# Will this change to a Trainium2 kernel pass its check?

The kernel runs 3 model parts in a row (gptneo, difft, gpt2xl) on the 8 cores of one Trainium2 chip. It is written with Tile and Bass and kept as a source tree under src/, which a build step joins into one file. The check builds it, runs it in the instruction-level simulator with the race detector on, and compares the outputs with a reference. The source before the change passes.

## The change

~~~diff
--- a/src/common/arena.py
+++ b/src/common/arena.py
@@ -22,16 +22,18 @@
         bisect.insort(placed, (at, at + size, born, dies))
         out[name] = at
     return out, max((p[1] for p in placed), default=0)
-def pack(rows, limit=0, tries=80):
+def pack(rows, limit=0, tries=400):
     rng = random.Random(1)
-    weight = {n: (d - b + 1) * size for n, (size, b, d) in rows.items()}
-    best = None
-    for i in range(tries):
-        names = sorted(rows, key=lambda n: (-weight[n] * (rng.uniform(0.3, 1.0) if i else 1.0), n))
-        got = place(rows, names)
-        best = got if best is None or got[1] < best[1] else best
+    names = sorted(rows, key=lambda n: (-(rows[n][2] - rows[n][1] + 1) * rows[n][0], n))
+    best = place(rows, names)
+    for _ in range(tries):
         if best[1] <= limit:
             break
+        got = place(rows, names)
+        best = got if got[1] < best[1] else best
+        top = max(names, key=lambda n: got[0][n] + rows[n][0])
+        at = names.index(top)
+        names.insert(rng.randrange(at) if at else 0, names.pop(at))
     return best
 def spans(order):
     first, last = {"start": -1, "end": len(order)}, {"start": -1, "end": len(order)}
--- a/src/common/ctx.py
+++ b/src/common/ctx.py
@@ -1,4 +1,5 @@
 from src.common.world import ACT, ALU
+LAST = {}
 class Ctx:
     def __init__(self, tc, ins, outs, arena):
         self.tc, self.nc, self.ins, self.outs, self.arena = tc, tc.nc, ins, outs, arena
@@ -21,5 +22,5 @@
         return nc.vector.tensor_scalar(out=out, in0=in_, scalar1=scale, scalar2=bias, op0=ALU.mult, op1=ALU.add)
 def chain(nc, out, pairs, first=True, last=True):
     for i, (lhsT, rhs) in enumerate(pairs):
-        nc.tensor.matmul(out, lhsT=lhsT, rhs=rhs, start=first and i == 0, stop=last and i == len(pairs) - 1)
+        LAST["pe"] = nc.tensor.matmul(out, lhsT=lhsT, rhs=rhs, start=first and i == 0, stop=last and i == len(pairs) - 1)
 
--- a/src/common/partial.py
+++ b/src/common/partial.py
@@ -10,7 +10,7 @@
     return out
 def shaped(ps, act):
     return ps if act.ndim == 2 else ps.rearrange("p (r o) -> p r o", r=act.shape[1])
-def run(k, chunk, w, acts, tiles, name, pieces, on="aav"):
+def run(k, chunk, w, acts, tiles, name, pieces, on="a"):
     nc, a = k.nc, k.arena
     n = chunk.tokens
     per = tiles // pieces
--- a/src/common/rows.py
+++ b/src/common/rows.py
@@ -9,11 +9,13 @@
         for i in range(n):
             nc.tensor.transpose(ps[:, i * 128 : (i + 1) * 128], y[:, :, m0 + i], a.get("ident")[:])
         k.evac(rows[:, m0 * 128 : (m0 + n) * 128], ps, on="a")
-        yield
+        if m0 + n < tiles:
+            yield
 def to_output(k, chunk, rows, out, stream):
     nc = k.nc
     width = rows.shape[1]
     whole = nc.dram_tensor(f"{chunk.name}_whole", [chunk.tokens, width], BF16)
     rows_to_root(k, whole[:, :], rows, stream, chunk.blocks)
+    yield
     nc.sync.dma_start(out=out[chunk.span, :], in_=whole[:, :])
 
--- a/src/common/stream.py
+++ b/src/common/stream.py
@@ -1,3 +1,5 @@
+from concourse import mybir
+from src.common.ctx import LAST
 RING = 16
 DESCRIPTOR = 1024
 class Weight:
@@ -12,28 +14,35 @@
 class Ring:
     def __init__(self, tc, name, count=RING):
         self.tc, self.sems, self.turn = tc, [tc.alloc_semaphore(f"{name}{i}") for i in range(count)], 0
-    def send(self, tiles, transfers):
+    def send(self, tiles, transfers, cap=DESCRIPTOR, after=None):
         sem = self.sems[self.turn % len(self.sems)]
         self.turn += 1
-        with self.tc.tile_critical(done={(sem, 16 * len(transfers)): tiles}):
+        with self.tc.tile_critical(done={(sem, 16 * len(transfers)): tiles}) as section:
             for engine, out, src in transfers:
-                engine.dma_start(out=out, in_=src, max_dma_last_dim=DESCRIPTOR).then_inc(sem, 16)
+                engine.dma_start(out=out, in_=src, max_dma_last_dim=cap).then_inc(sem, 16)
+        if after is not None:
+            wait = mybir.DependencyInfo(mybir.DependencyClass.Sync, mybir.DependencyReason.DATA)
+            self.tc.add_manual_dep(section, after.ins.name, wait, reason="a load that starts no earlier, to leave the DMA engines to the exchanges")
 class Stream:
     def __init__(self, k):
         self.k, self.lists, self.ring, self.weights = k, {}, Ring(k.tc, "load"), {}
-    def add(self, name, *sources):
-        self.lists[name] = sources
+    def add(self, name, *sources, turned=False, cap=DESCRIPTOR):
+        self.lists[name] = sources, turned, cap
     def issue(self, name):
         nc, a = self.k.nc, self.k.arena
         tiles, at, each = [], 0, None
+        sources, turned, cap = self.lists.pop(name)
         while f"{name}.{len(tiles)}" in a.table:
             piece = f"{name}.{len(tiles)}"
             tile, (p, kt, _) = a.new(piece), a.table[piece][0]
             each = each or kt
             transfers, col = [], 0
-            for src in self.lists[name]:
+            for src in sources:
                 cols = slice(col, col + src.shape[1])
                 col = cols.stop
+                if turned:
+                    transfers.append((nc.sync, tile[:, :, cols], src.rearrange("(p k) c -> p k c", p=p)[:, at : at + kt, :]))
+                    continue
                 full = min(kt, src.shape[0] // p - at)
                 step = full if src.shape[1] * 2 <= DESCRIPTOR else 1
                 for i in range(0, full, step or 1):
@@ -42,9 +51,8 @@
                 if full < kt:
                     rest = src.shape[0] - (at + full) * p
                     transfers.append((nc.sync, tile[:rest, full, cols], src[(at + full) * p :, :]))
-            self.ring.send([tile], transfers)
+            self.ring.send([tile], transfers, cap, LAST.get("pe"))
             tiles.append(tile)
             at += kt
         self.weights[name] = Weight(tiles, each)
-        del self.lists[name]
 
--- a/src/common/vectors.py
+++ b/src/common/vectors.py
@@ -1,23 +1,22 @@
 from src.common.world import BF16, F32
-ROWS = 3
+ROWS = 2
 TILES = {f"vec_rows{i}": ([128, 128], BF16, "start", "vec.turn") for i in range(ROWS)} | {f"vec_cols{i}": ([128, 128], F32, "start", "end") for i in range(ROWS)}
 class Vectors:
     def __init__(self, k):
         self.k, self.at = k, {}
-    def load(self, ring, tile, sources):
+    def load(self, tile, sources):
         k = self.k
-        rows, r, transfers = k.arena.new(f"vec_rows{tile}"), 0, []
+        rows, r, dma = k.arena.new(f"vec_rows{tile}"), 0, k.nc.gpsimd.dma_start
         k.nc.gpsimd.memset(rows[:], 0.0)
         for name, src in sources.items():
             full, rest = divmod(src.shape[0], 128)
             n = full + (rest > 0)
             self.at[name] = (tile, r, n)
-            transfers.append((k.nc.scalar, rows[r : r + full, :], src[: full * 128].rearrange("(k p) -> k p", p=128)))
+            dma(out=rows[r : r + full, :], in_=src[: full * 128].rearrange("(k p) -> k p", p=128))
             if rest:
-                transfers.append((k.nc.scalar, rows[r + full : r + n, :rest], src[full * 128 :].rearrange("(p k) -> k p", k=1)))
+                dma(out=rows[r + full : r + n, :rest], in_=src[full * 128 :].rearrange("(p k) -> k p", k=1))
             r += n
         assert r <= 128
-        ring.send([rows], transfers)
     def turn(self, tile):
         k = self.k
         ps = k.arena.bank("tp", [128, 128], BF16)
--- a/src/difft/finish.py
+++ b/src/difft/finish.py
@@ -5,10 +5,9 @@
     n = chunk.name
     y = a.new(f"{n}_y")
     yield from total.add_parts(k, f"{n}2", KT, PIECES[letter], a.get(f"{n}_x1"), y)
-    yield
     r = a.new(f"{n}_rows")
     yield from rows.to_rows(k, y[:], r[:], KT)
     if after:
         after(r)
-    rows.to_output(k, chunk, r[:], k.outs[1], n)
+    yield from rows.to_output(k, chunk, r[:], k.outs[1], n)
 
--- a/src/difft/plan.py
+++ b/src/difft/plan.py
@@ -16,7 +16,7 @@
     "d_cos": ([128, 4, 48], BF16, "d.const", every("qkv")),
     "d_sin": ([128, 4, 48], BF16, "d.const", every("qkv")),
     "d_h": ([128, KT, 128], BF16, "dA.qkv", every("qkv"), 2),
-    "d_rope": ([128, 2, 384], F32, "dA.qkv", every("qkv"), 2),
+    "d_rope": ([128, 2, 384], F32, "dA.qkv", every("qkv")),
     "d_qk": ([128, 2 * PAIR, DQ], BF16, "dA.qkv", every("qkv"), 2),
     "d_qT": ([DQ, PAIR, 512], BF16, "dA.qkv", every("attn")),
     "d_kT": ([DQ, PAIR, 512], BF16, "dA.qkv", every("attn")),
--- a/src/difft/proj.py
+++ b/src/difft/proj.py
@@ -7,7 +7,7 @@
     n = chunk.name
     mixT = a.get(f"{n}_mixT")
     acts = [mixT[:, c].rearrange("p r j t -> p (r j t)") for c in range(PAIR)]
-    yield from partial.run(k, chunk, k.w["d_wo"], acts, KT, f"{n}1", PIECES[letter])
+    yield from partial.run(k, chunk, k.w["d_wo"], acts, KT, f"{n}1", PIECES[letter], "av")
 def mid(k, letter, y):
     a, chunk = k.arena, CHUNKS[letter]
     n = chunk.name
--- a/src/gpt2xl/cache.py
+++ b/src/gpt2xl/cache.py
@@ -1,15 +1,18 @@
+from src.common.ctx import LAST
 from src.common.world import BF16
 from src.gpt2xl.config import DH, HEADS, PAIRS, SEQS
 from src.gpt2xl.plan import P
 HALF = SEQS // 2
-def load_keys(k, half):
+def load_keys(k, ring, half):
     src = k.ins[P + "k_past"][half * HALF : (half + 1) * HALF].rearrange("b h s e -> s (b h) e")
-    k.nc.sync.dma_start(out=k.arena.new("x_k")[:], in_=src)
-def load_values(k):
-    t = k.arena.new("x_v")
+    t = k.arena.new("x_k")
+    ring.send([t], [(k.nc.sync, t[:], src)], after=LAST.get("pe"))
+def load_values(k, ring):
+    t, transfers = k.arena.new("x_v"), []
     for b in range(0, SEQS, HALF):
         src = k.ins[P + "v_past"][b : b + HALF].rearrange("b h s e -> s (b h) e")
-        k.nc.sync.dma_start(out=t[:, b * HEADS : (b + HALF) * HEADS, :], in_=src)
+        transfers.append((k.nc.sync, t[:, b * HEADS : (b + HALF) * HEADS, :], src))
+    ring.send([t], transfers, after=LAST.get("pe"))
 def heads_of(j, b):
     at = b * HEADS + 2 * j
     return slice(at, at + (2 if j < PAIRS - 1 else 1))
@@ -17,7 +20,7 @@
     for j in range(PAIRS):
         for b in range(SEQS):
             yield j * SEQS + b, heads_of(j, b)
-def transpose_keys(k):
+def transpose_keys(k, ring):
     nc, a = k.nc, k.arena
     kT = a.new("x_kT")
     view = kT[:].rearrange("p (j b) s -> p j b s", b=SEQS)
@@ -33,6 +36,6 @@
                     nc.tensor.transpose(ps[:wide, j - j0, b, :], raw[:, heads, :].rearrange("s h e -> s (h e)"), a.get("ident")[:])
             k.evac(view[:wide, j0 : pairs.stop, half * HALF : (half + 1) * HALF, :], ps[:wide], on="a")
             if half == 0 and pairs.stop == PAIRS:
-                load_keys(k, 1)
+                load_keys(k, ring, 1)
             yield
 
--- a/src/gptneo/finish.py
+++ b/src/gptneo/finish.py
@@ -11,5 +11,5 @@
     yield
     r = a.new(f"{n}_rows")
     yield from rows.to_rows(k, y[:], r[:], KT)
-    rows.to_output(k, chunk, r[:], k.outs[0], n)
+    yield from rows.to_output(k, chunk, r[:], k.outs[0], n)
 
--- a/src/gptneo/norm.py
+++ b/src/gptneo/norm.py
@@ -2,29 +2,34 @@
 from src.common.rownorm import standardize
 from src.common.world import ALU, BF16, OWN
 from src.gptneo.config import CHUNKS, EPS, KT, WIDTH
-def load(k, ring, blocks=None):
-    for j in range(5) if blocks is None else blocks:
+def load(k, ring, blocks):
+    for j in blocks:
         t = k.arena.new(f"g_x{j}")
-        ring.send([t], [(k.nc.sync, t[:], k.ins["gptneo_x"][j * 128 : (j + 1) * 128, :])])
+        ring.send([t], [(k.nc.sync, t[:], k.ins["gptneo_x"][j * 128 : (j + 1) * 128, :])], cap=4096)
+def load_gains(k, ring):
+    t = k.arena.new("g_gb")
+    ring.send([t], [(k.nc.sync, t[:, i, :], k.ins[f"gptneo_{n}"][:].rearrange("(p k) -> p k", p=128)) for i, n in enumerate(("g_a", "b_a"))])
+    k.nc.scalar.copy(out=k.arena.new("g_gbf")[:], in_=t[:])
 def load_own(k):
     nc, x, t = k.nc, k.ins["gptneo_x"], k.arena.new("g_xown")
-    me = nc.sync.partition_id()
+    me = nc.gpsimd.partition_id()
     for j in range(5):
-        nc.sync.dma_start(out=t[j * OWN : (j + 1) * OWN, :], in_=x[bs.ds(me * OWN + j * 128, OWN), :])
+        nc.gpsimd.dma_start(out=t[j * OWN : (j + 1) * OWN, :], in_=x[bs.ds(me * OWN + j * 128, OWN), :])
+def standard(k, chunk):
+    for j in chunk.range:
+        xn = k.arena.new(f"g_xn{j}")
+        on = "a" if j == chunk.range[-1] else "v"
+        standardize(k, k.arena.get(f"g_x{j}")[:], xn[:], 128, WIDTH, EPS, on, xn[:])
+        yield
 def run(k, chunk):
     nc, a = k.nc, k.arena
-    g, b = k.vec["gptneo_g_a"], k.vec["gptneo_b_a"]
-    rows = []
-    for j in chunk.range:
-        xn = a.new(f"{chunk.name}_xn")
-        standardize(k, a.get(f"g_x{j}")[:], xn[:], 128, WIDTH, EPS, "av"[j != 1], xn[:])
-        rows.append(xn)
-    hT = a.get("g_hT")
+    gb, hT = a.get("g_gbf"), a.get("g_hT")
     for kt in range(KT):
         ps = a.bank(("tp", "at")[kt % 2], [128, chunk.tokens], BF16)
-        for i, xn in enumerate(rows):
-            nc.tensor.transpose(ps[:, i * 128 : (i + 1) * 128], xn[:, kt * 128 : (kt + 1) * 128], a.get("ident")[:])
-        k.evac(hT[:, kt, chunk.span], ps[:], scale=g[:, kt : kt + 1], bias=b[:, kt : kt + 1], on="av"[kt % 2])
+        for i, j in enumerate(chunk.range):
+            xn = a.get(f"g_xn{j}")[:].rearrange("t (p k) -> t k p", k=KT)
+            nc.tensor.transpose(ps[:, i * 128 : (i + 1) * 128], xn[:, kt, :], a.get("ident")[:])
+        k.evac(hT[:, kt, chunk.span], ps[:], scale=gb[:, 0, kt : kt + 1], bias=gb[:, 1, kt : kt + 1], on="av"[kt % 2])
         yield
 def residual(k):
     nc, a = k.nc, k.arena
--- a/src/gptneo/plan.py
+++ b/src/gptneo/plan.py
@@ -3,11 +3,13 @@
 from src.gptneo.config import CHUNKS, DH, HEADS, HIDDEN, KT, MT, PARTS, PIECES, WIDTH
 P = "gptneo_"
 SPEC = {P + n: cut(2, 1) for n in ("w_q", "w_k", "w_v", "w_up")} | {P + n: cut(2, 0) for n in ("w_o", "w_down")} | {P + "b_up": cut(1, 0)}
-VECTORS = ("g_a", "b_a", "b_o", "g_m", "b_m", "b_down", "b_up")
+VECTORS = ("b_o", "g_m", "b_m", "b_down", "b_up")
 COLS = HEADS * DH
 TILES = {
     "g_mean": ([128, 128], F32, "start", "gB.mid"),
-    "g_xown": ([80, WIDTH], BF16, "start", "g.own"),
+    "g_xown": ([80, WIDTH], BF16, "+g_xown", "g.own"),
+    "g_gb": ([128, 2, KT], BF16, "+g_gb", "+g_gb"),
+    "g_gbf": ([128, 2, KT], F32, "+g_gb", "gB.norm"),
     "g_hT": ([128, KT, 640], BF16, "gA.norm", "gB.qkv"),
     "g_qT": ([128, HEADS, 640], BF16, "gA.qkv", "gB.attn"),
     "g_kT": ([128, HEADS, 640], BF16, "gA.qkv", "gB.attn"),
@@ -22,11 +24,12 @@
 TILES |= st.rows("g_wup", [128, KT, HIDDEN], BF16, "gB.up", 4)
 TILES |= st.rows("g_wdown", [128, MT, WIDTH], BF16, ("gB.down", "gC.down"), 4)
 for j in range(5):
-    TILES[f"g_x{j}"] = ([128, WIDTH], BF16, "start", "gA.norm" if j < 2 else "gB.norm")
+    s = "AB"[j >= 2]
+    TILES[f"g_x{j}"] = ([128, WIDTH], BF16, "+g_x01" if j < 2 else "+g_x234", f"g{s}.stat")
+    TILES[f"g_xn{j}"] = ([128, WIDTH], BF16, f"g{s}.stat", f"g{s}.norm")
 for s, c in CHUNKS.items():
     n = c.name
     TILES |= {
-        f"{n}_xn": ([128, WIDTH], BF16, f"{n}.norm", f"{n}.norm", c.blocks),
         f"{n}_res": ([128, c.own, KT], F32, "g.own", "gA.fin" if s == "A" else ("gB.fin", "gC.fin")),
         f"{n}_mixT": ([128, HEADS, 8, c.blocks, 16], BF16, f"{n}.attn", f"{n}.wo"),
         f"{n}_x1": ([128, c.own, KT], F32, f"{n}.mid", f"{n}.mid"),
@@ -42,6 +45,8 @@
     }
     TILES |= partial.rows(f"{n}2", c, KT, PIECES, f"{n}.down", f"{n}.fin")
 def loads(stream, ins):
-    for n in ("w_q", "w_k", "w_v", "w_o", "w_up", "w_down"):
+    for n in ("w_q", "w_k", "w_v"):
+        stream.add("g_" + n.replace("_", ""), ins[P + n], turned=True, cap=4096)
+    for n in ("w_o", "w_up", "w_down"):
         stream.add("g_" + n.replace("_", ""), ins[P + n])
 
--- a/src/gptneo/proj.py
+++ b/src/gptneo/proj.py
@@ -7,7 +7,7 @@
     a, n = k.arena, chunk.name
     mixT = a.get(f"{n}_mixT")
     acts = [mixT[:, h].rearrange("p r j t -> p (r j t)") for h in range(HEADS)]
-    yield from partial.run(k, chunk, k.w["g_wo"], acts, KT, f"{n}1", PIECES)
+    yield from partial.run(k, chunk, k.w["g_wo"], acts, KT, f"{n}1", PIECES, "av")
 def mid(k, chunk):
     nc, a, n = k.nc, k.arena, chunk.name
     res, x1 = a.get(f"{n}_res"), a.new(f"{n}_x1")
--- a/src/order.py
+++ b/src/order.py
@@ -1,44 +1,48 @@
 TEXT = """
-+g_wq +g_wk +g_x +g_wv +g_xown
-gA.norm
-vec.turn
++g_x01 +g_gb +g_wq +g_wk +g_wv +g_x234 +g_xown
+gA.stat gA.norm
+gA.qkv*2 gA.attn*1 gB.stat*1 gA.qkv*1 gA.attn*1 gA.qkv*1 gB.stat*1 gA.qkv*2 gB.stat
 +g_wo +g_wup
-gA.qkv*2 gA.attn*1 gA.qkv*1 gA.attn*1 gA.qkv*3
-gA.attn*1 gB.norm*4 gA.attn*1 gB.norm*4 gA.attn*1 gB.norm*4 gA.attn gB.norm
-g.own d.const
+vec.turn gA.attn*2 gB.norm*5 gA.attn*1 gB.norm*5 gA.attn gB.norm
+g.own
 gA.wo
+gB.qkv*2 gB.attn*1 gB.qkv*1 gA.mid*2 gB.attn*1 gB.qkv*1 gA.mid gB.qkv
 +g_wdown
-gB.qkv*3 gA.mid*2 gB.qkv*1 gB.attn*1 gB.qkv*1 gA.mid gB.attn*1 gB.qkv*1 gB.attn*1 gB.qkv
-gB.attn*1 gA.up*2 gB.attn*1 gA.up*2 gB.attn*1 gA.up*2 gB.attn*1 gA.up*2 gB.attn
+gB.attn*2 gA.up*2 gB.attn*1 gA.up*2 gB.attn*1 gA.up*2 gB.attn*1 gA.up*2 gB.attn
+gB.wo d.const
+gA.up*4
 +d_wqkv +d_wo
-gB.wo
+gA.up*2 gB.mid*1 gA.up gB.mid*1 gA.down*1 gB.mid gA.down*4
 +x_k
-gA.up*6 gB.mid*1 gA.up gA.down*1 gB.mid*1 gA.down*1 gB.mid gA.down
-x.cache*3
-gB.up*4 gA.fin*2 gB.up*2 gA.fin*1 gB.up*2 x.cache*4 gB.up*4 dA.qkv*1 gB.up*2 dA.qkv gB.up
+gA.down
+gB.up*4 gA.fin*2 gB.up*2 gA.fin*1 gB.up*2 x.cache*2 gB.up*2 x.cache*2 gB.up*2 dA.qkv*1 gB.up*2 dA.qkv gB.up
 +d_wgu
-dA.attn*1 gB.down*1 gA.fin dA.attn*1 gB.down*2 dA.attn*1 gB.down*1 x.cache*2 dA.attn gB.down*1 dA.wo gB.down
-gC.down*2 dA.mid*1 gC.down*1 dA.mid gC.down
-+d_wdown +x_v
-gB.fin*2 x.cache gB.fin*1 dA.up*2 gC.fin*2 dA.up gC.fin*1 dA.down
-gB.fin
-+x_wqkv +x_wo
-dB.qkv*2 dA.fin*1 dB.attn*1 dB.qkv dA.fin dB.attn*1
-dC.qkv gC.fin dB.attn*1
-x.bias
+dA.attn*1 gB.down*1 gA.fin*1 dA.attn*1 gB.down*1 gA.fin*1 dA.attn*1 gB.down*1 x.cache*2 dA.attn gB.down*1 dA.wo gB.down
+gA.fin
++d_wdown
+gC.down*1 dA.mid*1 gC.down*1 dA.mid gC.down
+gB.fin*2 x.cache*2 gB.fin*1
+dA.up*2 gC.fin*2 dA.up gC.fin*1 dA.down
+x.cache gB.fin*1
+dB.qkv*2 dA.fin*1 dB.attn*1 dB.qkv dA.fin*1 dB.attn*1 dC.qkv*1 dA.fin*1 gB.fin*1 dB.attn*1 dC.qkv
++x_wqkv +x_wo x.bias
+gC.fin*1 dC.attn*1 dB.attn*1 gB.fin gC.fin*1 x.qkv*1 dC.attn*1 dB.attn dA.fin dC.attn*1
+dB.wo x.qkv dC.attn gC.fin
++x_v
+dC.wo
 +x_wup
-dC.attn*1 dB.attn*1 x.qkv*1 dC.attn*1 dB.attn x.qkv dC.attn*1
+x.attn*2 dB.mid*2 x.attn*2 dB.mid x.attn*1 dC.mid*1 x.attn*1
 +x_wdown
-dB.wo
-dC.attn
-dC.wo
-x.attn*5 dB.mid*2 x.attn*3 dB.mid x.attn dC.mid*1
-x.wo dC.mid
-dB.up*3 x.up*1 dB.up
-dB.down x.up
-dC.up*2 x.down dC.up
+dC.mid x.attn
+dB.up*2 x.wo dB.up
+dC.up
+dB.down
+dC.down
+x.up
 dB.fin*2
-dC.down
+x.down
+dB.fin*2
+dC.fin*3
 dB.fin
 x.fin
 dC.fin
--- a/src/schedule.py
+++ b/src/schedule.py
@@ -4,29 +4,25 @@
 from src.common.arena import Arena
 from src.common.ctx import Ctx
 from src.common.order import parse, play
-from src.common.stream import Ring, Stream
+from src.common.stream import Stream
 from src.common.vectors import Vectors
 from src.common.world import ENGINES
 from src.difft import enter as d_enter
 from src.difft import plan as d_plan
 from src.gpt2xl import enter as x_enter
 from src.gpt2xl import plan as x_plan
-from src.gptneo import norm as g_norm
 from src.gptneo import plan as g_plan
 BANKS = {"mm": (0, 3, 1), "at": (3, 3, 1), "tp": (6, 2, 1)}
-ORDERED = {ENGINES.PE}
+ORDERED = {ENGINES.PE, ENGINES.Activation, ENGINES.DVE, ENGINES.SP}
 def tables():
     return [consts.TILES, rownorm.TILES, colnorm.TILES, rsqrt.TILES, vectors.TILES, g_plan.TILES, d_plan.TILES, x_plan.TILES]
-def constants(k, ring):
+def constants(k):
     ins = k.ins
-    g_norm.load(k, ring, range(2))
     consts.build(k)
     k.vec = Vectors(k)
     named = lambda layer, names: {layer + n: ins[layer + n] for n in names}
-    k.vec.load(ring, 0, named(g_plan.P, g_plan.VECTORS[:2]))
-    k.vec.load(ring, 1, named(g_plan.P, g_plan.VECTORS[2:]) | named(d_plan.P, d_plan.VECTORS))
-    k.vec.load(ring, 2, named(x_plan.P, x_plan.VECTORS))
-    k.vec.turn(0)
+    k.vec.load(0, named(g_plan.P, g_plan.VECTORS) | named(d_plan.P, d_plan.VECTORS))
+    k.vec.load(1, named(x_plan.P, x_plan.VECTORS))
     consts.averager(k, "g_mean", 2048)
 def run(tc, ins, outs):
     places = parse(order.TEXT)
@@ -40,6 +36,6 @@
             loads(stream, ins)
         stack.enter_context(tc.manual_schedule(engines=ORDERED))
         with tc.nc.named_scope("start"):
-            constants(k, Ring(tc, "first", 10))
+            constants(k)
         play(k, places, stages.make(k, stream))
 
--- a/src/stages.py
+++ b/src/stages.py
@@ -31,6 +31,8 @@
     if what == "fin":
         return g_finish.run(k, letter, lambda: d_enter.Entry(k, letter, handed(k, letter)))
     chunk = G_CHUNKS[letter]
+    if what == "stat":
+        return g_norm.standard(k, chunk)
     if what == "norm":
         return g_norm.run(k, chunk)
     if what == "qkv":
@@ -59,11 +61,11 @@
         return d_mlp.down(k, letter)
     if what == "fin":
         return d_finish.run(k, letter, (lambda rows: x_enter.tokens(k, rows)) if letter == "A" else None)
-def gpt2xl(k, what):
+def gpt2xl(k, stream, what):
     if what == "bias":
         return once(lambda: (x_enter.constants(k), x_enter.biases(k)))
     if what == "cache":
-        return x_cache.transpose_keys(k)
+        return x_cache.transpose_keys(k, stream.ring)
     if what == "qkv":
         return x_enter.run(k)
     if what == "attn":
@@ -77,14 +79,18 @@
     if what == "fin":
         return x_mlp.finish(k)
 def load(k, stream, tile):
-    if tile == "g_x":
+    if tile == "g_x01":
+        return g_norm.load(k, stream.ring, range(2))
+    if tile == "g_x234":
         return g_norm.load(k, stream.ring, range(2, 5))
+    if tile == "g_gb":
+        return g_norm.load_gains(k, stream.ring)
     if tile == "g_xown":
         return g_norm.load_own(k)
     if tile == "x_k":
-        return x_cache.load_keys(k, 0)
+        return x_cache.load_keys(k, stream.ring, 0)
     if tile == "x_v":
-        return x_cache.load_values(k)
+        return x_cache.load_values(k, stream.ring)
     return stream.issue(tile)
 def make(k, stream):
     def stage(name):
@@ -92,11 +98,11 @@
             return once(lambda: load(k, stream, name[1:]))
         head, what = name.split(".")
         if head == "vec":
-            return once(lambda: (k.vec.turn(1), k.vec.turn(2)))
+            return once(lambda: (k.vec.turn(0), k.vec.turn(1)))
         if name == "d.const":
             return once(lambda: d_enter.constants(k))
         if head == "x":
-            return gpt2xl(k, what)
+            return gpt2xl(k, stream, what)
         letter = head[1:]
         return (gptneo if head[0] == "g" else difft)(k, letter, what)
     return stage
~~~

## Review

The diff removes a yield in src/difft/finish.py, adds one in to_output, and moves x.qkv*1 ahead of the last dA.fin in src/order.py. Starting from the name tokens that src/stages.py passes as the after callback: where is it defined, and which lines write and read what it hands to x.qkv?

~~~text
$ grep -rnE 'tokens\(|def (rows_to_root|to_rows|add_parts|run|tokens|constants|biases|play|parse|once|all_gather|gather|exchange)|\.rows\(|x_tok|x_rows' src
src/stages.py:23:def once(f):
src/stages.py:61:        return d_finish.run(k, letter, (lambda rows: x_enter.tokens(k, rows)) if letter == "A" else None)
src/gptneo/proj.py:6:def run(k, chunk):
src/gptneo/norm.py:14:def run(k, chunk):
src/gptneo/plan.py:20:    TILES |= st.rows(n, [128, KT, COLS], BF16, "gB.qkv", 2)
src/gptneo/plan.py:21:TILES |= st.rows("g_wo", [128, HEADS, WIDTH], BF16, "gB.wo")
src/gptneo/plan.py:22:TILES |= st.rows("g_wup", [128, KT, HIDDEN], BF16, "gB.up", 4)
src/gptneo/plan.py:23:TILES |= st.rows("g_wdown", [128, MT, WIDTH], BF16, ("gB.down", "gC.down"), 4)
src/gptneo/plan.py:35:    TILES |= partial.rows(f"{n}1", c, KT, PIECES, f"{n}.wo", f"{n}.mid")
src/gptneo/plan.py:36:    TILES |= spread.rows(n, c, KT, PIECES, f"{n}.mid", f"{n}.up")
src/gptneo/plan.py:43:    TILES |= partial.rows(f"{n}2", c, KT, PIECES, f"{n}.down", f"{n}.fin")
src/gptneo/finish.py:3:def run(k, part, enter):
src/gptneo/attention.py:3:from src.common.softmax import softmax_rows
src/gptneo/attention.py:6:def run(k, chunk):
src/gptneo/attention.py:19:        softmax_rows(k, s, p, a.new("g_stat"))
src/gptneo/qkv.py:4:def run(k, chunk):
src/schedule.py:20:def constants(k, ring):
src/schedule.py:31:def run(tc, ins, outs):
src/common/world.py:17:    def tokens(self):
src/common/partial.py:13:def run(k, chunk, w, acts, tiles, name, pieces, on="aav"):
src/common/spread.py:20:def gathered(k, name, tiles, pieces):
src/common/total.py:3:def add_parts(k, name, tiles, pieces, res, out, then=None):
src/common/order.py:1:def parse(text):
src/common/order.py:8:def play(k, order, stages):
src/common/rows.py:3:def to_rows(k, y, rows, tiles):
src/common/exchange.py:8:def all_gather(k, got, sent, stream):
src/common/exchange.py:12:def rows_to_root(k, got, sent, stream, blocks):
src/common/exchange.py:14:def gather_tokens(k, got, sent, stream):
src/common/exchange.py:18:def gather_columns(k, got, sent, stream):
src/common/softmax.py:6:def softmax_rows(k, s, p, stat):
src/difft/proj.py:5:def run(k, letter):
src/difft/plan.py:32:TILES |= st.rows("d_wqkv", [128, KT, 576], BF16, every("qkv"), 2)
src/difft/plan.py:33:TILES |= st.rows("d_wo", [DQ, PAIR, WIDTH], BF16, every("wo"))
src/difft/plan.py:34:TILES |= st.rows("d_wgu", [128, KT, 2 * HIDDEN], BF16, every("up"), 2)
src/difft/plan.py:35:TILES |= st.rows("d_wdown", [128, MT, WIDTH], BF16, every("down"))
src/difft/plan.py:45:    TILES |= spread.rows(f"{n}1", c, KT, PIECES[s], f"g{s}.fin", f"{n}.qkv")
src/difft/plan.py:46:    TILES |= partial.rows(f"{n}1", c, KT, PIECES[s], f"{n}.wo", f"{n}.mid")
src/difft/plan.py:47:    TILES |= spread.rows(f"{n}2", c, KT, PIECES[s], f"{n}.mid", f"{n}.up")
src/difft/plan.py:48:    TILES |= partial.rows(f"{n}2", c, KT, PIECES[s], f"{n}.down", f"{n}.fin")
src/difft/enter.py:7:def constants(k):
(53 lines in all)
~~~

The grep placed the callback at src/stages.py:61 but hid the definition of tokens among the 13 unprinted lines; src/stages.py:61 calls it through x_enter, the name under which a context line of the diff in src/schedule.py imports enter from src.gpt2xl. Which tiles does tokens fill there, and which does the first step of x.qkv read?

~~~text
$ cat -n src/gpt2xl/enter.py | sed -n '1,70p'
1	from src.common.ctx import chain
2	from src.common.exchange import gather_tokens, scatter_sequences
3	from src.common.world import ALU, F32
4	from src.gpt2xl.config import COLS, KT, SCALE, TOKENS, WIDTH, rows_of
5	from src.gpt2xl.norm import norm
6	from src.gpt2xl.plan import P
7	def constants(k):
8	    nc, a = k.nc, k.arena
9	    half = a.new("x_half")
10	    nc.gpsimd.memset(half[:], 0.0)
11	    nc.gpsimd.memset(half[:64, 0:1], SCALE)
12	    nc.gpsimd.memset(half[64:, 1:2], SCALE)
13	def biases(k):
14	    nc, a, ins = k.nc, k.arena, k.ins
15	    t = a.new("x_bqkv")
16	    for i, n in enumerate(("b_q", "b_k", "b_v")):
17	        nc.gpsimd.dma_start(out=t[:, i * COLS : (i + 1) * COLS], in_=ins[P + n][:].partition_broadcast(TOKENS))
18	    for t, n in (("x_bo", "b_o"), ("x_bdown", "b_down")):
19	        nc.sync.dma_start(out=a.new(t)[:], in_=ins[P + n][:].partition_broadcast(TOKENS))
20	def tokens(k, rows):
21	    a = k.arena
22	    gather_tokens(k, a.new("x_in")[:, :1536], rows[1::2, :], "x")
23	def run(k):
24	    nc, a = k.nc, k.arena
25	    x, res = a.get("x_in"), a.new("x_res")
26	    nc.vector.tensor_copy(out=x[:, 1536:], in_=x[:, :64])
27	    nc.gpsimd.tensor_tensor(out=res[:], in0=x[:TOKENS], in1=a.get("x_bo")[:], op=ALU.add)
28	    h = norm(k, x[:TOKENS], P + "g_a", P + "b_a")
29	    yield
30	    w, out = k.w["x_wqkv"], a.new("x_qkv")
31	    for lo in range(0, 3 * COLS, 300):
32	        ps = a.bank("mm", [TOKENS, 300], F32)
33	        chain(nc, ps[:], [(h[: rows_of(kt), kt, :], w(kt)[: rows_of(kt), lo : lo + 300]) for kt in range(KT)])
34	        nc.vector.tensor_tensor(out=out[:, lo : lo + 300], in0=ps[:], in1=a.get("x_bqkv")[:, lo : lo + 300], op=ALU.add)
35	        yield
36	    mine = a.new("x_mine")
37	    nc.gpsimd.memset(mine[:, 3 * WIDTH :], 0.0)
38	    scatter_sequences(k, mine[:, : 3 * WIDTH], out[:], "x")
~~~

tokens takes the tile x_in and starts gather_tokens into it at src/gpt2xl/enter.py:22; the first step of x.qkv gets x_in and writes its last columns at lines 25-26. The diff moves the yields around that callback, so how many steps does to_rows give before it, and does to_output still follow it at once?

~~~text
$ cat -n src/common/rows.py | sed -n '1,25p'
1	from src.common.exchange import rows_to_root
2	from src.common.world import BF16
3	def to_rows(k, y, rows, tiles):
4	    nc, a = k.nc, k.arena
5	    own = y.shape[1]
6	    for m0 in range(0, tiles, 8):
7	        n = min(8, tiles - m0)
8	        ps = a.bank("tp", [own, n * 128], BF16)
9	        for i in range(n):
10	            nc.tensor.transpose(ps[:, i * 128 : (i + 1) * 128], y[:, :, m0 + i], a.get("ident")[:])
11	        k.evac(rows[:, m0 * 128 : (m0 + n) * 128], ps, on="a")
12	        yield
13	def to_output(k, chunk, rows, out, stream):
14	    nc = k.nc
15	    width = rows.shape[1]
16	    whole = nc.dram_tensor(f"{chunk.name}_whole", [chunk.tokens, width], BF16)
17	    rows_to_root(k, whole[:, :], rows, stream, chunk.blocks)
18	    nc.sync.dma_start(out=out[chunk.span, :], in_=whole[:, :])
~~~

The step count of dA.fin decides whether tokens runs before x.qkv, and the earlier listing showed add_parts, play and the exchanges in src/common. Where does add_parts yield?

~~~text
$ grep -rnE 'yield|PIECES =|def |^KT|^MT|KT, |reserve|release|next\(|semaphore|tile_critical|barrier' src/common
src/common/world.py:17:    def tokens(self):
src/common/world.py:20:    def own(self):
src/common/world.py:23:    def start(self):
src/common/world.py:26:    def span(self):
src/common/world.py:29:    def range(self):
src/common/world.py:31:    def part(self, name, first, blocks):
src/common/world.py:34:def cut(dims, at):
src/common/partial.py:4:def rows(name, chunk, tiles, pieces, made, used):
src/common/partial.py:11:def shaped(ps, act):
src/common/partial.py:13:def run(k, chunk, w, acts, tiles, name, pieces, on="aav"):
src/common/partial.py:31:            yield
src/common/ctx.py:3:    def __init__(self, tc, ins, outs, arena):
src/common/ctx.py:6:    def evac(self, out, in_, scale=None, bias=None, on=None):
src/common/ctx.py:22:def chain(nc, out, pairs, first=True, last=True):
src/common/arena.py:9:def size_of(shape, dtype, bufs):
src/common/arena.py:12:def place(rows, names):
src/common/arena.py:25:def pack(rows, limit=0, tries=80):
src/common/arena.py:36:def spans(order):
src/common/arena.py:42:def rows_of(order, tables):
src/common/arena.py:55:    def __init__(self, tc, order, tables, banks):
src/common/arena.py:60:    def open(self, stack):
src/common/arena.py:63:    def new(self, name):
src/common/arena.py:68:    def get(self, name):
src/common/arena.py:70:    def bank(self, group, shape, dtype):
src/common/colnorm.py:13:    def __init__(self, k, x, averager, eps, gain, bias=None):
src/common/colnorm.py:17:    def add(self, ms):
src/common/colnorm.py:27:    def finish(self, spread):
src/common/spread.py:3:def rows(name, chunk, tiles, pieces, made, used):
src/common/spread.py:11:    def __init__(self, k, name, chunk, tiles, pieces):
src/common/spread.py:13:    def tiles(self, piece):
src/common/spread.py:15:    def new(self, piece):
src/common/spread.py:17:    def send(self, piece, h):
src/common/spread.py:20:def gathered(k, name, tiles, pieces):
src/common/total.py:3:def add_parts(k, name, tiles, pieces, res, out, then=None):
src/common/total.py:14:        yield
src/common/stream.py:4:    def __init__(self, tiles, each):
src/common/stream.py:6:    def __call__(self, kt):
src/common/stream.py:8:def rows(name, shape, dtype, dies, pieces=1):
src/common/stream.py:13:    def __init__(self, tc, name, count=RING):
src/common/stream.py:14:        self.tc, self.sems, self.turn = tc, [tc.alloc_semaphore(f"{name}{i}") for i in range(count)], 0
(71 lines in all)
~~~

In src/common/rows.py to_rows yields after each group of 8 tiles, line 12, and to_output sends both transfers together, lines 17-18; total.py yields at line 14. Starting from the PIECES and KT names in the hunk of src/difft/finish.py: what values fix the number of steps, and what span does x_in have?

~~~text
$ grep -rnE 'PIECES = |PIECES, |^KT|, KT.* = |^WIDTH|range\(pieces|for .*pieces|"x_(in|k|v|kT|res|bo|bqkv|half|bdown)"|_rows"|every = |def every|[*] ?1 |count|islice|steps|next\(' src
src/stages.py:84:    if tile == "x_k":
src/stages.py:86:    if tile == "x_v":
src/gptneo/proj.py:15:    yield from total.add_parts(k, f"{n}1", KT, PIECES, res, x1, norm.add)
src/gptneo/config.py:2:WIDTH, KT = 2048, 16
src/gptneo/config.py:9:PIECES = 2
src/gptneo/mlp.py:5:from src.gptneo.config import KT, MT, PARTS, PIECES, WHOLE
src/gptneo/plan.py:3:from src.gptneo.config import CHUNKS, DH, HEADS, HIDDEN, KT, MT, PARTS, PIECES, WIDTH
src/gptneo/plan.py:35:    TILES |= partial.rows(f"{n}1", c, KT, PIECES, f"{n}.wo", f"{n}.mid")
src/gptneo/plan.py:36:    TILES |= spread.rows(n, c, KT, PIECES, f"{n}.mid", f"{n}.up")
src/gptneo/plan.py:41:        f"{n}_rows": ([c.own, WIDTH], BF16, f"{n}.fin", f"{n}.fin"),
src/gptneo/plan.py:43:    TILES |= partial.rows(f"{n}2", c, KT, PIECES, f"{n}.down", f"{n}.fin")
src/gptneo/finish.py:2:from src.gptneo.config import KT, PARTS, PIECES, WHOLE
src/gptneo/finish.py:9:    yield from total.add_parts(k, f"{n}2", KT, PIECES, a.get(f"{WHOLE[part]}_res")[:, own, :], y, entry.add)
src/gptneo/finish.py:12:    r = a.new(f"{n}_rows")
src/common/partial.py:7:    for i in range(pieces):
src/common/partial.py:19:    for piece in range(pieces):
src/common/arena.py:71:        first, count, each = self.banks[group]
src/common/arena.py:72:        flat = self.ps.tile([128, each * BANK // 4], F32, name=f"ps_{group}", tag=group, bufs=count, offset=first * BANK)
src/common/colnorm.py:53:        for piece in range(spread.pieces):
src/common/spread.py:6:    for i in range(pieces):
src/common/spread.py:18:        every = self.k.arena.new(f"{self.name}_all{piece}")
src/common/spread.py:21:    every = [k.arena.get(f"{name}_all{i}") for i in range(pieces)]
src/common/total.py:6:    for piece in range(pieces):
src/common/stream.py:11:    return {f"{name}.{i}": ([p, min(each, kt - i * each), c], dtype, f"+{name}", dies) for i in range(pieces)}
src/common/stream.py:13:    def __init__(self, tc, name, count=RING):
src/common/stream.py:14:        self.tc, self.sems, self.turn = tc, [tc.alloc_semaphore(f"{name}{i}") for i in range(count)], 0
src/common/order.py:14:            count = 0
src/common/order.py:15:            while n is None or count < n:
src/common/order.py:17:                    next(live[stage])
src/common/order.py:21:                count += 1
src/common/order.py:23:        assert g is None or next(g, "done") == "done", f"order: {stage} is not finished"
src/common/pipeline.py:1:def rounds(items, *steps):
src/common/pipeline.py:4:    for n in range(len(items) + len(steps) - 1):
src/common/pipeline.py:5:        for i, step in enumerate(steps):
src/order.py:6:gA.qkv*2 gA.attn*1 gA.qkv*1 gA.attn*1 gA.qkv*3
src/order.py:7:gA.attn*1 gB.norm*4 gA.attn*1 gB.norm*4 gA.attn*1 gB.norm*4 gA.attn gB.norm
src/order.py:11:gB.qkv*3 gA.mid*2 gB.qkv*1 gB.attn*1 gB.qkv*1 gA.mid gB.attn*1 gB.qkv*1 gB.attn*1 gB.qkv
src/order.py:12:gB.attn*1 gA.up*2 gB.attn*1 gA.up*2 gB.attn*1 gA.up*2 gB.attn*1 gA.up*2 gB.attn
src/order.py:16:gA.up*6 gB.mid*1 gA.up gA.down*1 gB.mid*1 gA.down*1 gB.mid gA.down
src/order.py:18:gB.up*4 gA.fin*2 gB.up*2 gA.fin*1 gB.up*2 x.cache*4 gB.up*4 dA.qkv*1 gB.up*2 dA.qkv gB.up
(84 lines in all)
~~~

The listing of src/common showed place, pack, spans, rows_of and the Arena methods at arena.py:9-70, and the diff rewrites pack and spans of many tiles. How do spans turn the order of stages into live ranges, does placement include everything live, and what do new and get refuse?

~~~text
$ cat -n src/common/arena.py | sed -n '1,80p'
1	import bisect
2	import math
3	import random
4	from concourse import mybir
5	from src.common.world import F32
6	ALIGN = 32
7	BANK = 2048
8	CAPACITY = 212_800
9	def size_of(shape, dtype, bufs):
10	    per = math.prod(shape[1:]) * mybir.dt.size(dtype)
11	    return (per + ALIGN - 1) // ALIGN * ALIGN * bufs
12	def place(rows, names):
13	    placed, out = [], {}
14	    for name in names:
15	        size, born, dies = rows[name]
16	        at = 0
17	        for off, end, b, d in placed:
18	            if b <= dies and born <= d:
19	                if off - at >= size:
20	                    break
21	                at = max(at, end)
22	        bisect.insort(placed, (at, at + size, born, dies))
23	        out[name] = at
24	    return out, max((p[1] for p in placed), default=0)
25	def pack(rows, limit=0, tries=80):
26	    rng = random.Random(1)
27	    weight = {n: (d - b + 1) * size for n, (size, b, d) in rows.items()}
28	    best = None
29	    for i in range(tries):
30	        names = sorted(rows, key=lambda n: (-weight[n] * (rng.uniform(0.3, 1.0) if i else 1.0), n))
31	        got = place(rows, names)
32	        best = got if best is None or got[1] < best[1] else best
33	        if best[1] <= limit:
34	            break
35	    return best
36	def spans(order):
37	    first, last = {"start": -1, "end": len(order)}, {"start": -1, "end": len(order)}
38	    for i, (stage, _) in enumerate(order):
39	        first.setdefault(stage, i)
40	        last[stage] = i
41	    return first, last
42	def rows_of(order, tables):
43	    first, last = spans(order)
44	    table, rows = {}, {}
45	    for part in tables:
46	        for name, (shape, dtype, born, dies, *rest) in part.items():
47	            assert name not in table, name
48	            bufs = rest[0] if rest else 1
49	            table[name] = (shape, dtype, bufs)
50	            end = max(last[d] for d in (dies if isinstance(dies, tuple) else (dies,)))
51	            rows[name] = (size_of(shape, dtype, bufs), first[born], end)
52	            assert first[born] <= end, name
53	    return table, rows
54	class Arena:
55	    def __init__(self, tc, order, tables, banks):
56	        self.tc, self.banks, self.last = tc, banks, {}
57	        self.table, rows = rows_of(order, tables)
58	        self.offsets, self.high = pack(rows, CAPACITY)
59	        assert self.high <= CAPACITY, f"arena: {self.high} bytes of {CAPACITY}"
60	    def open(self, stack):
61	        self.sb = stack.enter_context(self.tc.tile_pool(name="arena", bufs=1))
62	        self.ps = stack.enter_context(self.tc.psum_pool(name="banks", bufs=1))
63	    def new(self, name):
64	        shape, dtype, bufs = self.table[name]
65	        tile = self.sb.tile(list(shape), dtype, name=name, tag=name, bufs=bufs, offset=self.offsets[name])
66	        self.last[name] = tile
67	        return tile
68	    def get(self, name):
69	        return self.last[name] if name in self.last else self.new(name)
70	    def bank(self, group, shape, dtype):
71	        first, count, each = self.banks[group]
72	        flat = self.ps.tile([128, each * BANK // 4], F32, name=f"ps_{group}", tag=group, bufs=count, offset=first * BANK)
73	        if dtype != F32:
74	            flat = flat[:].bitcast(dtype)
75	        flat = flat[: shape[0], : math.prod(shape[1:])]
76	        if len(shape) == 2:
77	            return flat
78	        names = "abcd"[: len(shape) - 1]
79	        return flat.rearrange(f"p ({' '.join(names)}) -> p {' '.join(names)}", **dict(zip(names, shape[1:])))
~~~

Arena.get at src/common/arena.py:69 makes a fresh, unwritten tile when the name is not yet made, and pack honours inclusive spans in places at lines 17-21. The grep did not show difft PIECES nor the spans of x_in. From PIECES in src/difft/plan.py: which value has letter A, and which KT applies?

~~~text
$ grep -rnE 'PIECES|KT, |KT = |MT =|WIDTH =|WIDTH, |\.fin"|def every|every =|every\("up|"x_|gather|lambda s|CHUNKS =|Chunk\(' src/difft
src/difft/proj.py:4:from src.difft.config import CHUNKS, EPS, KT, PAIR, PIECES
src/difft/proj.py:10:    yield from partial.run(k, chunk, k.w["d_wo"], acts, KT, f"{n}1", PIECES[letter])
src/difft/proj.py:16:    yield from total.add_parts(k, f"{n}1", KT, PIECES[letter], y, x1, norm.add)
src/difft/proj.py:17:    norm.finish(Spread(k, f"{n}2", chunk, KT, PIECES[letter]))
src/difft/config.py:2:WIDTH, KT = 1536, 12
src/difft/config.py:4:HIDDEN, MT = 512, 4
src/difft/config.py:6:CHUNKS = {"A": Chunk("dA", 0, 1), "B": Chunk("dB", 1, 2), "C": Chunk("dC", 3, 1)}
src/difft/config.py:7:PIECES = {"A": 1, "B": 2, "C": 1}
src/difft/mlp.py:3:from src.common.spread import gathered
src/difft/mlp.py:5:from src.difft.config import CHUNKS, HIDDEN, KT, MT, PIECES
src/difft/mlp.py:8:    hid, w, x = a.new(f"{chunk.name}_hid"), k.w["d_wgu"], gathered(k, f"{chunk.name}2", KT, PIECES[letter])
src/difft/mlp.py:23:    yield from partial.run(k, chunk, k.w["d_wdown"], [hid[:, m, :] for m in range(MT)], KT, f"{n}2", PIECES[letter])
src/difft/plan.py:3:from src.difft.config import CHUNKS, DQ, DV, HIDDEN, KT, MT, PAIR, PIECES, WIDEST, WIDTH
src/difft/plan.py:7:def every(stage):
src/difft/plan.py:18:    "d_h": ([128, KT, 128], BF16, "dA.qkv", every("qkv"), 2),
src/difft/plan.py:30:    "d_silu": ([128, 2, WIDEST], F32, "dA.up", every("up"), 2),
src/difft/plan.py:32:TILES |= st.rows("d_wqkv", [128, KT, 576], BF16, every("qkv"), 2)
src/difft/plan.py:34:TILES |= st.rows("d_wgu", [128, KT, 2 * HIDDEN], BF16, every("up"), 2)
src/difft/plan.py:40:        f"{n}_x1": ([128, c.own, KT], F32, f"{n}.mid", f"{n}.fin"),
src/difft/plan.py:42:        f"{n}_y": ([128, c.own, KT], BF16, f"{n}.fin", f"{n}.fin"),
src/difft/plan.py:43:        f"{n}_rows": ([c.own, WIDTH], BF16, f"{n}.fin", f"{n}.fin"),
src/difft/plan.py:45:    TILES |= spread.rows(f"{n}1", c, KT, PIECES[s], f"g{s}.fin", f"{n}.qkv")
src/difft/plan.py:46:    TILES |= partial.rows(f"{n}1", c, KT, PIECES[s], f"{n}.wo", f"{n}.mid")
src/difft/plan.py:47:    TILES |= spread.rows(f"{n}2", c, KT, PIECES[s], f"{n}.mid", f"{n}.up")
src/difft/plan.py:48:    TILES |= partial.rows(f"{n}2", c, KT, PIECES[s], f"{n}.down", f"{n}.fin")
src/difft/enter.py:5:from src.difft.config import CHUNKS, CUT, EPS, HEAD_GAIN, KT, PIECES, WIDTH
src/difft/enter.py:30:        self.norm.finish(Spread(self.k, f"{self.chunk.name}1", self.chunk, KT, PIECES[self.letter]))
src/difft/finish.py:2:from src.difft.config import CHUNKS, KT, PIECES
src/difft/finish.py:7:    yield from total.add_parts(k, f"{n}2", KT, PIECES[letter], a.get(f"{n}_x1"), y)
src/difft/qkv.py:4:from src.difft.config import CHUNKS, DQ, DV, KT, PAIR, PIECES, SCALE
src/difft/qkv.py:19:    pieces = PIECES[letter]
src/difft/qkv.py:24:            every = a.get(f"{chunk.name}1_all{i}")[:].rearrange("p r m (j t) -> p j m r t", j=chunk.blocks)
~~~

The earlier listings placed add_parts in src/common/total.py at line 3, its loop over the pieces at line 6 and a yield at line 14. Does that yield come once per piece, and after which work on the piece?

~~~text
$ cat -n src/common/total.py | sed -n '1,20p'
1	from src.common.ctx import chain
2	from src.common.world import ALU, F32
3	def add_parts(k, name, tiles, pieces, res, out, then=None):
4	    nc, a = k.nc, k.arena
5	    own, per = out.shape[1], tiles // pieces
6	    for piece in range(pieces):
7	        got = a.get(f"{name}_got{piece}")
8	        ps = a.bank("mm", [128, per, own], F32)
9	        chain(nc, ps.rearrange("p m t -> p (m t)"), [(a.get("ident")[:], got[:, r, :]) for r in range(8)])
10	        ms = slice(piece * per, (piece + 1) * per)
11	        nc.vector.tensor_tensor(out=out[:, :, ms], in0=ps.rearrange("p m t -> p t m"), in1=res[:, :, ms], op=ALU.add)
12	        if then:
13	            then(ms)
14	        yield
~~~

total.py:14 yields once per piece, PIECES for dA is 1 and KT 12, so the third dA.fin step of the changed order reaches tokens before x.qkv. Open: banks held over yields beside gB.norm*5, d_rope with one buffer, the on string of partial.run, ring semaphores. From Arena.bank and d_rope: who takes banks and rope tiles, and which loops are pipelined?

~~~text
$ grep -rnE 'bank\(|d_rope|rope\(|rounds\(|on\[|"g_stat"|new\("d_' src
src/gptneo/norm.py:24:        ps = a.bank(("tp", "at")[kt % 2], [128, chunk.tokens], BF16)
src/gptneo/norm.py:34:        ps = a.bank("tp", [128, 8, 80], BF16)
src/gptneo/mlp.py:13:        outs = [a.bank("mm", [128, 8, chunk.own], F32) for _ in ms]
src/gptneo/plan.py:17:    "g_stat": ([128, 3], F32, "gA.attn", "gB.attn", 4),
src/gptneo/attention.py:13:        s = a.bank("at", [128, nk * 128], F32)
src/gptneo/attention.py:19:        softmax_rows(k, s, p, a.new("g_stat"))
src/gptneo/attention.py:22:        ps = a.bank("tp", [128, nk * 128], BF16)
src/gptneo/attention.py:29:        m = a.bank("at", [128, 128], F32)
src/gptneo/attention.py:33:    yield from rounds([(h, i) for h in range(HEADS) for i in chunk.range], scores, turn, mix)
src/gptneo/qkv.py:9:            ps = a.bank("mm", [128, chunk.tokens], F32)
src/gptneo/qkv.py:14:            ps = a.bank("mm", [128, HEADS * DH], F32)
src/common/partial.py:23:            ps = a.bank("mm", [128, each, n], F32)
src/common/partial.py:27:            k.evac(out[:, :, m0 : m0 + each, :], ps.rearrange("p g (s o) -> p s g o", s=8), on=on[turn % len(on)])
src/common/arena.py:70:    def bank(self, group, shape, dtype):
src/common/colnorm.py:34:        ps = a.bank("at", [128, 2, nt], F32)
src/common/total.py:8:        ps = a.bank("mm", [128, per, own], F32)
src/common/rows.py:8:        ps = a.bank("tp", [own, n * 128], BF16)
src/common/vectors.py:23:        ps = k.arena.bank("tp", [128, 128], BF16)
src/common/pipeline.py:1:def rounds(items, *steps):
src/difft/mlp.py:10:        gate, lift = a.bank("mm", [128, chunk.tokens], F32), a.bank("mm", [128, chunk.tokens], F32)
src/difft/mlp.py:13:        t = a.new("d_silu")
src/difft/plan.py:19:    "d_rope": ([128, 2, 384], F32, "dA.qkv", every("qkv"), 2),
src/difft/enter.py:12:    gh, ghb = a.new("d_gh"), a.new("d_ghb")
src/difft/enter.py:15:    lam, x, c = a.new("d_lam"), a.new("d_lamx"), a.new("d_cut")
src/difft/attention.py:11:    e, st, p = a.new("d_e"), a.new("d_stat"), a.new("d_p")
src/difft/attention.py:13:        s = a.bank("at", [128, nk], F32)
src/difft/attention.py:27:        pt = a.bank("tp", [128, (i + 1) * 128], BF16)
src/difft/attention.py:30:        pT = a.new("d_pT")
src/difft/attention.py:34:        m = a.bank("at", [128, DV], F32)
src/difft/attention.py:36:        mix, ms = a.new("d_mix"), a.new("d_ms")
src/difft/attention.py:43:        mt = a.bank("tp", [DQ, PAIR, 128], BF16)
src/difft/attention.py:48:    yield from rounds([(i,) for i in chunk.range], lambda i: (odds(k, i),), turn, mix, settle)
src/difft/qkv.py:7:    r = a.new("d_rope")
src/difft/qkv.py:22:        h = a.new("d_h")
src/difft/qkv.py:26:        ps, pv = a.bank("mm", [128, 2 * PAIR * DQ], F32), a.bank("mm", [128, DV], F32)
src/difft/qkv.py:30:        qk = a.new("d_qk")
src/difft/qkv.py:35:        pt = a.bank("tp", [DQ, 2 * PAIR, 128], BF16)
src/difft/qkv.py:41:    yield from rounds([(j,) for j in chunk.range], project, turn)
src/gpt2xl/norm.py:9:    ps = a.bank("tp", [128, KT, TOKENS], BF16)
src/gpt2xl/mlp.py:11:    ps = a.bank("mm", [TOKENS, COLS], F32)
(53 lines in all)
~~~

partial.py:27 indexes on by modulus of its length, so the new strings are in range; d_rope is taken once per call at src/difft/qkv.py:7, its readers still unread. gB.norm takes tp and at in turn, and gptneo attention takes the same groups in rounds. Does src/gptneo/attention.py hold a bank across a yield, so that five norm steps could wrap the ring?

~~~text
$ cat -n src/gptneo/attention.py | sed -n '1,40p'
1	from src.common.ctx import chain
2	from src.common.pipeline import rounds
3	from src.common.softmax import softmax_rows
4	from src.common.world import BF16, F32
5	from src.gptneo.config import DH, HEADS
6	def run(k, chunk):
7	    nc, a = k.nc, k.arena
8	    qT, kT, v, ident = (a.get(n) for n in ("g_qT", "g_kT", "g_v", "ident"))
9	    mixT = a.new(f"{chunk.name}_mixT")
10	    def scores(h, i):
11	        lo = max(0, i - 2)
12	        nk = i - lo + 1
13	        s = a.bank("at", [128, nk * 128], F32)
14	        nc.tensor.matmul(s, lhsT=qT[:, h, i * 128 : (i + 1) * 128], rhs=kT[:, h, lo * 128 : (i + 1) * 128], start=True, stop=False)
15	        if i >= 2:
16	            nc.tensor.matmul(s[:, :128], lhsT=ident[:], rhs=a.get("mask_far")[:], start=False, stop=False)
17	        nc.tensor.matmul(s[:, (nk - 1) * 128 :], lhsT=ident[:], rhs=a.get("mask_causal")[:], start=False, stop=True)
18	        p = a.new("g_p")[:, : nk * 128]
19	        softmax_rows(k, s, p, a.new("g_stat"))
20	        return lo, nk, p
21	    def turn(h, i, lo, nk, p):
22	        ps = a.bank("tp", [128, nk * 128], BF16)
23	        for b in range(nk):
24	            nc.tensor.transpose(ps[:, b * 128 : (b + 1) * 128], p[:, b * 128 : (b + 1) * 128], ident[:])
25	        pT = a.new("g_pT")[:, : nk * 128]
26	        k.evac(pT, ps, on="va"[h])
27	        return lo, nk, pT
28	    def mix(h, i, lo, nk, pT):
29	        m = a.bank("at", [128, 128], F32)
30	        chain(nc, m, [(v[:, lo + b, h * DH : (h + 1) * DH], pT[:, b * 128 : (b + 1) * 128]) for b in range(nk)])
31	        k.evac(mixT[:, h, :, i - chunk.first, :], m.rearrange("p (r t) -> p r t", r=8), on="a")
32	        return ()
33	    yield from rounds([(h, i) for h in range(HEADS) for i in chunk.range], scores, turn, mix)
~~~

In src/gptneo/attention.py scores, turn and mix each take a bank and consume it before returning, lines 13-31, so no bank is held over a yield and gB.norm*5 is safe there. Open are the ring semaphores, which six further sends now share, and the new wait on LAST. From tile_critical and add_manual_dep in the diff: where does the library define them and their done conditions?

~~~text
$ grep -rnE 'def (tile_critical|add_manual_dep|manual_schedule|alloc_semaphore)|done\b.*(sem|critical|dict)|critical.*done|class .*Critical|add_manual_dep\(' lib/concourse
(library or docs, not printed)
~~~

The grep pointed to lib/concourse/tile_rust.pyi: tile_critical at line 849 with done at 854, and add_manual_dep at 675. The ring of 16 semaphores is now shared with g_x0, g_x1, g_gb, x_k and x_v. What do the lines from 849 say of a semaphore that is reused in a later section's done condition?

~~~text
$ cat -n lib/concourse/tile_rust.pyi | sed -n '836,905p'
(library or docs, not printed)
~~~

The stub lines 836-905 give the signature of tile_critical and say nothing of a semaphore reused in a later done condition, so the ring hazard stays open. The step count, the norm and attention banks and the evac index are closed by lines read; packing, d_rope and the manual wait stay open with it. Does the changed kernel pass the check?

## Verdict

1. The change reorders stages, makes Activation, DVE and SP ordered, moves yields in dA.fin, changes loads and packing, and delays loads behind LAST.
2. The heaviest risk is x.qkv*1, now ahead of the last dA.fin. Arena.get (arena.py:69) would make an unwritten x_in if tokens had not run. PIECES A is 1 and KT 12 (difft/config.py:2,7): step 1 is the piece (total.py:14), step 2 the first 8 tiles, step 3 the last 4, then tokens and rows_to_root, because the late yields are gone. Three dA.fin*1 precede x.qkv*1, so x_in is taken in time.
3. gB.norm*5 wraps tp and at, but gptneo attention consumes each bank in its own step (attention.py:13-31), and norm does too.
4. The turned weights put channel p*KT+k at row p, tile k; the gains and the transposed view in gB.norm use the same order.
5. partial.py:27 takes on by modulus, so "a" and "av" are in range.
6. Open: semaphore reuse in the ring of 16, which the stub did not explain; the old stream used the same ring. Open too: the packed height against 212800 (arena.py:59), d_rope with one buffer (taken once per call, qkv.py:7, readers unread), and the direction of add_manual_dep, likely backward in program order. Each likely holds, so the kernel likely passes.

Forecast: passes.

## The check

~~~text
tile_stack_gptneo_difft_gpt2xl.py: 45 modules, 1493 lines
Relative error of output 0 in the simulator: 4.206e-03
Relative error of output 1 in the simulator: 5.975e-03
Relative error of output 2 in the simulator: 7.247e-03
1 passed
~~~

## What the pass rests on

The kernel passed, which fits the count that the third dA.fin step runs tokens before x.qkv*1, though a pass does not show why. The tile x_in, taken at src/gpt2xl/enter.py:22 and 25, is the one at stake. Which lines of the tree name it, and over which stages does its table entry hold its bytes?

~~~text
$ grep -rnE 'x_in"|x_res"|"x_qkv"' src
src/gpt2xl/mlp.py:17:    res, w, hid, b = a.get("x_res"), k.w["x_wup"], a.new("x_hid"), k.vec["gpt2xl_b_up"]
src/gpt2xl/mlp.py:43:    parts, s, res, out = a.get("x_parts"), a.new("x_sum"), a.get("x_res"), a.new("x_out")
src/gpt2xl/plan.py:19:    "x_in": ([64, WIDTH], BF16, "dA.fin", "x.qkv"),
src/gpt2xl/plan.py:20:    "x_res": ([TOKENS, WIDTH], F32, "x.qkv", "x.fin"),
src/gpt2xl/plan.py:24:    "x_qkv": ([TOKENS, 3 * COLS], BF16, "x.qkv", "x.qkv"),
src/gpt2xl/enter.py:22:    gather_tokens(k, a.new("x_in")[:, :1536], rows[1::2, :], "x")
src/gpt2xl/enter.py:25:    x, res = a.get("x_in"), a.new("x_res")
src/gpt2xl/enter.py:30:    w, out = k.w["x_wqkv"], a.new("x_qkv")
~~~

x_in lives from dA.fin to x.qkv in src/gpt2xl/plan.py:19, its fill is src/gpt2xl/enter.py:22 and its use begins at line 25 through get, which makes a missing tile. What would the library or the simulator say of a read from a tile that nothing wrote: is it refused at the build or reported as uninitialized in the run?

~~~text
$ grep -rnE '[Uu]ninitiali[sz]ed|never written|not written|unwritten|read before|before it is written|potentially conflicting' lib/concourse
(library or docs, not printed)
~~~

The diff shows src/difft/finish.py only around the removed yield; src/ now holds the changed version. Which lines stand between add_parts and to_rows there?

~~~text
$ cat -n src/difft/finish.py | sed -n '1,16p'
1	from src.common import rows, total
2	from src.difft.config import CHUNKS, KT, PIECES
3	def run(k, letter, after=None):
4	    a, chunk = k.arena, CHUNKS[letter]
5	    n = chunk.name
6	    y = a.new(f"{n}_y")
7	    yield from total.add_parts(k, f"{n}2", KT, PIECES[letter], a.get(f"{n}_x1"), y)
8	    r = a.new(f"{n}_rows")
9	    yield from rows.to_rows(k, y[:], r[:], KT)
10	    if after:
11	        after(r)
12	    yield from rows.to_output(k, chunk, r[:], k.outs[1], n)
~~~

src/difft/finish.py shows add_parts, line 7, followed at once by line 8, and the stub bass_interp_rust.pyi says of check_uninitialized_reads that, while it is on (its default), a read raises if its bytes were never written or were last written through a different tensor; no line on a refusal at the build was printed. Does one more yield in dA.fin, as before the change, leave x.qkv to read x_in ahead of its fill?

With the late yields gone, the third dA.fin step runs tokens, and x.qkv*1 comes after that step. With the yield back for letter A alone, tokens falls to the last dA.fin, after x.qkv*1; get at src/gpt2xl/enter.py:25 then makes a fresh tile, whose first 64 columns the vector engine copies unwritten. Table, spans and packing stay the same.

~~~diff
--- a/src/difft/finish.py
+++ b/src/difft/finish.py
@@ -5,6 +5,8 @@
     n = chunk.name
     y = a.new(f"{n}_y")
     yield from total.add_parts(k, f"{n}2", KT, PIECES[letter], a.get(f"{n}_x1"), y)
+    if after:
+        yield
     r = a.new(f"{n}_rows")
     yield from rows.to_rows(k, y[:], r[:], KT)
     if after:
~~~

Bad read: the build likely succeeds, and the simulator likely stops at the tensor_copy of src/gpt2xl/enter.py:26, reading x_in as uninitialized or as bytes last written through another tensor.

~~~text
tile_stack_gptneo_difft_gpt2xl.py: 45 modules, 1495 lines
E   concourse.bass_interp.WorkerFailure: Worker process crashed during simulation: 1 (exit code 1), 2 (exit code 1), 3 (exit code 1), 4 (exit code 1), 5 (exit code 1), 6 (exit code 1), 7 (exit code 1), 8 (exit code 1)
E   Worker 1 raised RuntimeError: Attempt to read data for sbuf tensor x_in_3195 (id: 293) accessed memory that's potentially conflicting with
E     - g_wdown.3_1050 (debug: Some(OpDebugInfo(OpDebugInfoData { op_name: None, tensorizer_id: None, filename: Some("tile_stack_gptneo_difft_gpt2xl.py"), lineno: Some(106), bass_funcname: Some("common_arena__Arena.new"), kernel_name: Some("test_tile_stack_gptneo_difft_gpt2xl:timed_kernel/g_wdown"), 
E    [len(self.mem_ids) = 396]
E   caused by RuntimeError: in instruction I-3197: OpDebugInfo(OpDebugInfoData { op_name: None, tensorizer_id: None, filename: Some("tile_stack_gptneo_difft_gpt2xl.py"), lineno: Some(1049), bass_funcname: Some("gpt2xl_enter__run"), kernel_name: Some("test_tile_stack_gptneo_difft_gpt2xl:timed_kernel/x.qkv"), 
E   (The other workers' errors are in this exception's `raised`, and on stderr.)
1 failed
~~~

## Why

In src/difft/finish.py the yield after add_parts is gone, and in src/common/rows.py to_rows no longer yields after its last group, so the third dA.fin step calls tokens, which starts the gather into x_in. The changed src/order.py has three dA.fin*1 before x.qkv*1. With one yield restored for letter A, tokens fell behind x.qkv*1, and Arena.get made a fresh x_in; worker 1 failed in gpt2xl_enter__run, on a read of x_in that conflicted with g_wdown.3. That run bears out the mechanism. The runs do not isolate the ring semaphores, the packing, the single d_rope buffer or the manual wait on LAST.

In the source before the change and in the changed version, which both passed, tokens came before the first x.qkv step; in the version that failed, it came after.

Read before the verdict: src/gpt2xl/enter.py:1-70, src/common/rows.py:1-25, src/common/arena.py:1-80, src/common/total.py:1-20, src/gptneo/attention.py:1-40, lib/concourse/tile_rust.pyi:836-905.
